# Will this change to a Trainium2 kernel pass its check?

The kernel runs 3 model parts in a row (fnetb, mingru, cerebras) on the 8 cores of one Trainium2 chip. It is written with Tile and Bass and kept as a source tree under src/, which a build step joins into one file. The check builds it, runs it in the instruction-level simulator with the race detector on, and compares the outputs with a reference. The source before the change passes.

## The change

~~~diff
--- a/src/cerebras/keys.py
+++ b/src/cerebras/keys.py
@@ -11,11 +11,9 @@
             i, part = divmod(self.n, 3)
             w, at = c.stream.use(f"key{i}"), 4 + self.n % 4
             bank = ring.take(c, at)
-            for q in (0, 1):
-                for s in (0, 1):
-                    to = bank[:, 256 * q : 256 * q + 256].rearrange("p (f s n) -> p s f n", f=2, s=2)[:, s]
-                    lhsT = w[:, 2 * part + q, 128 * s : 128 * s + 128]
-                    ins = c.PE.matmul(to, lhsT=lhsT, rhs=c.mem["ident"][:].rearrange("p (f n) -> p f n", f=2), start=True, stop=True)
+            for s in range(4):
+                to = bank[:].rearrange("p (f s n) -> p s f n", f=4, s=4)[:, s]
+                ins = c.PE.matmul(to, lhsT=w[:, part, 128 * s : 128 * s + 128], rhs=c.mem["ident"][:].rearrange("p (f n) -> p f n", f=4), start=True, stop=True)
             v = c.pe.by(ins)
             c.holds(c.pe, bank, c.mem["ident"], c.stream.by_name[f"key{i}"].tensor)
             if part == 2:
--- a/src/cerebras/mix.py
+++ b/src/cerebras/mix.py
@@ -10,10 +10,10 @@
     c, mem, out = core, core.mem, core.bank[1]
     wait(c.PE, c.dve, ready)
     waits(c.PE, [t.now for t in c.cached])
-    for q in range(96):
-        for s in (0, 1):
-            lhsT, rhs = mem["values"][:, q, 128 * s : 128 * s + 128], mem["weights_t"][:, s, 2 * q : 2 * q + 2]
-            ins = c.PE.matmul(out[:, 2 * q : 2 * q + 2], lhsT=lhsT, rhs=rhs, start=False, stop=q == 95 and s == 1, skip_group_check=True)
+    for q in range(48):
+        for s in range(4):
+            lhsT, rhs = mem["values"][:, q, 128 * s : 128 * s + 128], mem["weights_t"][:, s, 4 * q : 4 * q + 4]
+            ins = c.PE.matmul(out[:, 4 * q : 4 * q + 4], lhsT=lhsT, rhs=rhs, start=False, stop=q == 47 and s == 3, skip_group_check=True)
     wait(c.DVE, c.pe, c.pe.by(ins))
     v = c.dve.by(c.DVE.tensor_copy(mem["mix_t"][:], out[:, 0:192]))
     c.holds(c.pe, *c.names("new_v", "spread", "values", "weights_t"), out)
--- a/src/cerebras/plan.py
+++ b/src/cerebras/plan.py
@@ -1,27 +1,27 @@
 from src.common.arena import BF, F32
 TENSORS = {
     "v_bias": ("const", 5440, (1, 384), BF), "o_bias": ("const", 6208, (1, 192), BF), "ones32": ("const", 6592, (128, 1), F32),
-    "parity": ("const", 6624, (128, 192), BF),
-    "flipped_keys": ("keys", 0, (128, 192, 128), BF), "values": ("values", 0, (128, 96, 256), BF),
+    "quarter": ("const", 6624, (128, 192), BF),
+    "flipped_keys": ("keys", 0, (128, 192, 128), BF), "values": ("values", 0, (128, 48, 512), BF),
     "row_in": ("act", 16896, (64, 768), BF), "rows_in": ("act", 23040, (64, 768), BF), "stat_in": ("act", 39584, (64, 8), F32),
-    "raw_in": ("act", 39616, (64, 12), F32), "all_mix": ("act", 25728, (128, 8, 192), BF),
+    "raw_in": ("act", 39616, (64, 12), F32), "all_mix": ("act", 6144, (128, 8, 192), BF),
     "all_x": ("act", 18432, (128, 8, 102), F32), "x_sent": ("act", 29600, (128, 102), F32), "h_t": ("act", 3072, (128, 12, 64), BF), "q_t": ("act", 4608, (128, 192), BF),
-    "k_t": ("act", 4992, (128, 192), BF), "qk": ("act", 5376, (128, 192), F32), "new_v": ("act", 24576, (64, 384), BF),
-    "spread": ("act", 25344, (64, 3, 64), BF), "scores": ("act", 0, (128, 192), F32), "weights": ("act", 768, (64, 384), F32),
-    "twice": ("act", 23040, (64, 3, 2, 128), BF), "weights_t": ("act", 37728, (128, 2, 192), BF), "mix_t": ("act", 38496, (128, 192), BF),
+    "k_t": ("act", 4992, (128, 192), BF), "qk": ("act", 5376, (128, 192), F32), "new_v": ("act", 36608, (64, 384), BF),
+    "spread": ("act", 37376, (64, 3, 64), BF), "scores": ("act", 0, (128, 192), F32), "weights": ("act", 768, (64, 384), F32),
+    "fourfold": ("act", 23040, (64, 3, 4, 128), BF), "weights_t": ("act", 34656, (128, 4, 192), BF), "mix_t": ("act", 36192, (128, 192), BF),
     "x_own": ("act", 28800, (128, 192), F32), "end_bias": ("act", 30368, (1, 192), BF),
     "x_slice": ("act", 30752, (128, 192), BF), "peak": ("act", 31136, (64, 16), F32), "y_own": ("act", 31200, (128, 192), BF),
     "wide_rows": ("act", 31584, (128, 1536), BF), "h2_t": ("act", 0, (128, 12, 128), BF), "hidden3": ("act", 3072, (128, 6, 128), BF),
     **{f"all_hidden{n}": ("act", 6144 + 4096 * n, (128, 8, 256), BF) for n in range(3)}, "all_y": ("act", 0, (128, 8, 192), BF),
 }
-def two_by_two(source):
-    return source.rearrange("b h s e -> (b h s e)").rearrange("(q p x) -> p q x", p=128, x=256)
+def by_fours(source):
+    return source.rearrange("b h s e -> (b h s e)").rearrange("(q p x) -> p q x", p=128, x=512)
 def keys(ins, first, last):
-    source = two_by_two(ins["cerebras_k_past"])
-    return [(f"key{i}", source[:, 6 * i : 6 * i + 6, :], (128, 6, 256), 2) for i in range(first, last)]
+    source = by_fours(ins["cerebras_k_past"])
+    return [(f"key{i}", source[:, 3 * i : 3 * i + 3, :], (128, 3, 512), 2) for i in range(first, last)]
 def values(ins, tensor, first, last, key):
-    source = two_by_two(ins["cerebras_v_past"])
-    return [(f"value{i}", source[:, 6 * i : 6 * i + 6, :], tensor, tensor[:, 6 * i : 6 * i + 6, :], key) for i in range(first, last)]
+    source = by_fours(ins["cerebras_v_past"])
+    return [(f"value{i}", source[:, 3 * i : 3 * i + 3, :], tensor, tensor[:, 3 * i : 3 * i + 3, :], key) for i in range(first, last)]
 def heads(ins):
     fours = lambda name: ins[name].rearrange("(k c p) d -> k p c d", p=128, c=4)
     return [(f"c{n}{k}", fours(f"cerebras_w_{n}")[k], (128, 4, 384), 2) for n in "qkv" for k in range(3)]
--- a/src/cerebras/prepare.py
+++ b/src/cerebras/prepare.py
@@ -2,10 +2,11 @@
 def build(core):
     c, V, mem = core, core.DVE, core.mem
     V.memset(mem["ones32"][:], 1.0)
-    v = c.dve.by(V.memset(mem["parity"][:], 0.0))
+    v = c.dve.by(V.memset(mem["quarter"][:], 0.0))
     wait(V, c.dve, v)
-    on = mem["parity"][:].rearrange("p (q f) -> p q f", f=2)
-    V.memset(on[0:64, :, 0], 1.0)
-    c.dve.by(V.memset(on[64:128, :, 1], 1.0))
-    c.holds(c.dve, *c.names("ones32", "parity"))
+    on = mem["quarter"][:].rearrange("p (q f) -> p q f", f=4)
+    for f in range(4):
+        ins = V.memset(on[32 * f : 32 * f + 32, :, f], 1.0)
+    c.dve.by(ins)
+    c.holds(c.dve, *c.names("ones32", "quarter"))
 
--- a/src/cerebras/weights.py
+++ b/src/cerebras/weights.py
@@ -15,10 +15,10 @@
     r, w = softmax.exponentials(c, c.bank[3][0:64, 0:384], c.bank[2][0:64, 0:3], mem["weights"], peak, ready, SCALE)
     wait(c.DVE, c.dve, r)
     wait(c.ACT, c.dve, r)
-    out, source = mem["twice"], mem["weights"][:].rearrange("p (i s n) -> p i s n", i=3, s=2)
+    out, source = mem["fourfold"], mem["weights"][:].rearrange("p (i s n) -> p i s n", i=3, s=4)
     for i in range(3):
-        to = out[:, i].rearrange("p s (f n) -> p s f n", f=2)
-        inp = source[:, i].unsqueeze(2).broadcast_to([64, 2, 2, 64])
+        to = out[:, i].rearrange("p s (f n) -> p s f n", f=4)
+        inp = source[:, i].unsqueeze(2).broadcast_to([64, 4, 4, 32])
         if i == 2:
             a = c.act.by(c.ACT.activation(to, inp, COPY, scale=peak[:, 6 + i : 7 + i]))
         else:
@@ -34,14 +34,16 @@
     c, mem = core, core.mem
     wait(c.PE, c.dve, d)
     wait(c.PE, c.act, a)
-    for s in (0, 1):
-        for i in range(3):
-            to = c.bank[0][:, 192 * s : 192 * s + 192].rearrange("p (b h) -> p h b", h=3)[:, i]
-            ins = c.PE.matmul(to, lhsT=mem["twice"][:, i, s, :], rhs=mem["ident"][0:64, 0:64], start=True, stop=True)
-    wait(c.DVE, c.pe, c.pe.by(ins))
-    mask = mem["parity"][:].unsqueeze(1).broadcast_to([128, 2, 192])
-    v = c.dve.by(c.DVE.tensor_tensor(mem["weights_t"][:], c.bank[0][:, 0:384].rearrange("p (s f) -> p s f", s=2), mask, op=A.mult))
-    c.holds(c.pe, *c.names("twice", "ident"), c.bank[0])
-    c.holds(c.dve, *c.names("weights_t", "parity"), c.bank[0])
+    mask = mem["quarter"][:].unsqueeze(1).broadcast_to([128, 2, 192])
+    for half, bank in enumerate((c.bank[0], c.bank[3])):
+        for s in (0, 1):
+            for i in range(3):
+                to = bank[:, 192 * s : 192 * s + 192].rearrange("p (b h) -> p h b", h=3)[:, i]
+                ins = c.PE.matmul(to, lhsT=mem["fourfold"][:, i, 2 * half + s, :], rhs=mem["ident"][0:64, 0:64], start=True, stop=True)
+        wait(c.DVE, c.pe, c.pe.by(ins))
+        out = mem["weights_t"][:, 2 * half : 2 * half + 2, :]
+        v = c.dve.by(c.DVE.tensor_tensor(out, bank[:, 0:384].rearrange("p (s f) -> p s f", s=2), mask, op=A.mult))
+    c.holds(c.pe, *c.names("fourfold", "ident"), c.bank[0], c.bank[3])
+    c.holds(c.dve, *c.names("weights_t", "quarter"), c.bank[0], c.bank[3])
     return v
 
~~~

## Review

The change regroups the cerebras key and value caches from 256-wide to 512-wide rows and moves several tiles in plan.py. Which files make up src/, so that the readers and writers of these tiles can be found?

~~~text
$ wc -l src/*
    1 src/NAME
  206 src/build.py
    3 src/cerebras/config.py
   43 src/cerebras/dense.py
   11 src/cerebras/finish.py
   44 src/cerebras/heads.py
   32 src/cerebras/intake.py
   29 src/cerebras/keys.py
   27 src/cerebras/mix.py
   28 src/cerebras/out.py
   32 src/cerebras/plan.py
   10 src/cerebras/prepare.py
   33 src/cerebras/scores.py
   46 src/cerebras/weights.py
   38 src/cerebras/widen.py
   25 src/common/arena.py
   36 src/common/columns.py
   23 src/common/consts.py
   53 src/common/core.py
   67 src/common/exchange.py
   30 src/common/flip.py
   55 src/common/norm.py
    7 src/common/project.py
   12 src/common/ready.py
    7 src/common/ring.py
   18 src/common/rsqrt.py
    8 src/common/shared.py
   27 src/common/softmax.py
   86 src/common/stream.py
   44 src/common/sums.py
   21 src/common/tick.py
   18 src/fnetb/angles.py
   19 src/fnetb/columns.py
    3 src/fnetb/config.py
   22 src/fnetb/down.py
   35 src/fnetb/finish.py
   17 src/fnetb/plan.py
   34 src/fnetb/tables.py
   30 src/fnetb/tokens.py
   28 src/fnetb/up.py
   17 src/main.py
   63 src/mingru/carry.py
    4 src/mingru/config.py
   48 src/mingru/gates.py
   17 src/mingru/out.py
   23 src/mingru/plan.py
   16 src/mingru/scan.py
   27 src/mingru/sides.py
   24 src/mingru/trail.py
   28 src/mingru/up.py
   26 src/plan.py
  162 src/schedule.py
 1763 total
~~~

The listing showed 51 source files, with src/schedule.py at 162 lines. What does the second half of the schedule issue, after the first 80 lines?

~~~text
$ cat -n src/schedule.py | sed -n '81,160p'
81	    wait(c.ACT, c.dve, kept[1])
82	    c.keys.flip("aaa")
83	    warm(c, 20)
84	    scaled = norm.scale(c, pieces, False, v)
85	    flipped = flip(c, mem["xt1"], scaled, mingru.GAIN)
86	    warm(c, 12)
87	    ready = sums.share(c, 1, mem["xt1"], flipped)
88	    c.links.to_root(0, lambda r: gather[128 * r : 128 * r + 128, :], mem["keep"][:])
89	    c.holds(c.pool, mem["keep"], gather)
90	    c.holds(c.dve, mem["keep"])
91	    c.holds(c.act, mem["keep"])
92	    preload(c, F.Sigmoid)
93	    gates.forget_and_feed(c, mem["xt1"], 0, ready[0])
94	    begun = sides.begin(c, mem["xt1"])
95	    gates.forget_and_feed(c, mem["xt1"], 1, ready[1])
96	    joined = carry.join(c, scan.ends(c))
97	    sided = sides.end(c, mem["xt1"], begun)
98	    carry.exchange(c, joined)
99	    c.stream.pump()
100	    prepared = trail.prepare(c, sided)
101	    c.keys.flip("aaaaaaaaaaaa")
102	    counts = trail.trail(c, carry.combine(c, carry.receive(c)), prepared)
103	    warm(c, 10)
104	    c.stream.pump()
105	    product = lambda s: out.product(c, s, "go", 6, lambda f: (c.dve, counts[s, f]), "out_bias")
106	    sums.send(c, 2, product(1))
107	    product(0)
108	def gated_part(c):
109	    mem = c.mem
110	    c.keys.flip("aaaaaa")
111	    summed = sums.receive(c, 2)
112	    c.stream.pump()
113	    ready = turn_over(c, 2, summed, mingru.EPS, False, mem["xt0"], mingru.MLP_GAIN, keep=mem["keep"], flips="aaaa", idle=12)
114	    counts = gated.up(c, mem["xt0"], ready)
115	    c.stream.pump()
116	    product = lambda s: out.product(c, s, "md", 8, lambda f: (c.dve, counts[f // 2, s]))
117	    sums.send(c, 3, product(1))
118	    product(0)
119	def hand_over(c):
120	    summed = sums.receive(c, 3)
121	    a, d = sums.copy(c, 0, c.mem["keep"], [n for _, n in summed])
122	    wait(c.POOL, c.act, a)
123	    wait(c.POOL, c.dve, d)
124	    keep = c.mem["keep"]
125	    c.stream.pump()
126	    v = c.links.fan_out(c.links.rows, c.mem["row_in"][:], lambda r: keep[64 * (r % 2) : 64 * (r % 2) + 64, :])
127	    c.marks["rows"] = (c.pool, v)
128	    c.sliced = c.links.fan_out(c.links.slices, c.mem["x_slice"][:], lambda r: keep[:, 192 * (r % 4) : 192 * (r % 4) + 192])
129	    c.holds(c.pool, *c.names("keep", "row_in", "x_slice"))
130	    return v
131	def attention(c, arrived, gather):
132	    mem = c.mem
133	    prepare.build(c)
134	    c.links.to_root(1, lambda r: gather[128 * r : 128 * r + 128, :], mem["keep"][:])
135	    c.holds(c.pool, mem["keep"])
136	    c.stream.pump()
137	    while c.keys.n < BANKS:
138	        c.keys.flip("ad"[c.keys.n % 2])
139	        c.stream.pump()
140	    normalized = intake.normalize(c, arrived)
141	    warm(c, 24)
142	    ready = intake.flip(c, normalized)
143	    warm(c, 12)
144	    q, k = heads.query_and_key(c, ready)
145	    v = heads.value(c)
146	    preload(c, F.Exp)
147	    multiplied = scores.multiply(c, q, k)
148	    scored = scores.cached(c, c.keys, q)
149	    new = scores.new(c, multiplied)
150	    c.stream.pump()
151	    d, a, spread = weights.rows(c, scored, new)
152	    mix.new(c, spread, v)
153	    mixed = mix.cached(c, weights.columns(c, d, a))
154	    preload(c, F.Gelu_apprx_tanh)
155	    mix.exchange(c, mixed)
156	def dense_part(c, gathers):
157	    output.exchange(c, output.project(c))
158	    c.holds(c.pool, gathers[1])
159	    c.stream.pump()
160	    warm(c, 90)
~~~

The listing showed src/common/arena.py at 25 lines, the likely place of the tile offsets. What unit do the offsets of plan.py have, and what guards a tile that overlaps another?

~~~text
$ cat -n src/common/arena.py | sed -n '1,25p'
1	from concourse import mybir
2	BF, F32 = mybir.dt.bfloat16, mybir.dt.float32
3	REGION = {"const": (0, 7168), "keys": (7168, 49152), "values": (56320, 49152), "ring": (105472, 67584), "act": (173056, 39744)}
4	END = 212800
5	class Arena:
6	    def __init__(self, nc):
7	        self.nc, self.base = nc, -(-nc.sbuf_base // 32) * 32
8	        nc.alloc_sbuf_tensor("arena", [128, END], mybir.dt.uint8)
9	        self.banks = [nc.alloc_psum_tensor(f"bank{i}", [128, 512], F32) for i in range(8)]
10	        self.at = {}
11	    def place(self, name, region, offset, shape, dtype=BF):
12	        start, size = REGION[region]
13	        n = 2 if dtype == BF else 4
14	        for d in shape[1:]:
15	            n *= d
16	        assert offset + n <= size, (name, offset + n, size)
17	        assert offset % 32 == 0, name
18	        t = self.nc.alloc_sbuf_tensor_at(name, list(shape), dtype, offset=self.base + start + offset)
19	        self.at[name] = t
20	        return t
21	    def plan(self, table):
22	        for name, row in table.items():
23	            self.place(name, *row)
24	    def __getitem__(self, name):
25	        return self.at[name]
~~~

schedule.py lines 152-155 showed mix.new, mix.cached and mix.exchange. Which engine and waits carry them?

~~~text
$ cat -n src/cerebras/mix.py | sed -n '1,27p'
1	from src.common.tick import wait, waits
2	def new(core, spread, valued):
3	    c, mem = core, core.mem
4	    wait(c.PE, c.dve, spread)
5	    wait(c.PE, c.act, valued)
6	    for i in range(3):
7	        to = c.bank[1][:, 0:192].rearrange("p (b h) -> p h b", h=3)[:, i]
8	        c.PE.matmul(to, lhsT=mem["new_v"][:, 128 * i : 128 * i + 128], rhs=mem["spread"][:, i, :], start=i == 0, stop=False, skip_group_check=True)
9	def cached(core, ready):
10	    c, mem, out = core, core.mem, core.bank[1]
11	    wait(c.PE, c.dve, ready)
12	    waits(c.PE, [t.now for t in c.cached])
13	    for q in range(96):
14	        for s in (0, 1):
15	            lhsT, rhs = mem["values"][:, q, 128 * s : 128 * s + 128], mem["weights_t"][:, s, 2 * q : 2 * q + 2]
16	            ins = c.PE.matmul(out[:, 2 * q : 2 * q + 2], lhsT=lhsT, rhs=rhs, start=False, stop=q == 95 and s == 1, skip_group_check=True)
17	    wait(c.DVE, c.pe, c.pe.by(ins))
18	    v = c.dve.by(c.DVE.tensor_copy(mem["mix_t"][:], out[:, 0:192]))
19	    c.holds(c.pe, *c.names("new_v", "spread", "values", "weights_t"), out)
20	    c.holds(c.dve, mem["mix_t"], out)
21	    return v
22	def exchange(core, mixed):
23	    c, mem = core, core.mem
24	    waits(c.POOL, [c.links.sent.now, c.links.lent.now])
25	    wait(c.POOL, c.dve, mixed)
26	    c.links.gather(c.links.mix, mem["all_mix"][:], mem["mix_t"][:])
27	    c.holds(c.pool, mem["mix_t"], mem["all_mix"])
~~~

arena.py lines 11-20 showed byte offsets within a region, checked for size and 32-byte multiples only. Which banks and waits does weights.py use before its changed lines?

~~~text
$ cat -n src/cerebras/weights.py | sed -n '1,46p'
1	from concourse import mybir
2	from src.common import softmax
3	from src.common.tick import wait
4	from src.cerebras.config import SCALE
5	A = mybir.AluOpType
6	COPY = mybir.ActivationFunctionType.Copy
7	def rows(core, scored, new):
8	    c, mem, peak = core, core.mem, core.mem["peak"]
9	    wait(c.PE, c.dve, scored)
10	    for i in range(3):
11	        lhsT = mem["scores"][:].rearrange("p (b h) -> p h b", h=3)[:, i]
12	        ins = c.PE.transpose(c.bank[3][0:64, 128 * i : 128 * i + 128], lhsT, mem["ident32"][:])
13	    v = c.pe.by(ins)
14	    ready = [(c.pe, v), (c.pe, new)]
15	    r, w = softmax.exponentials(c, c.bank[3][0:64, 0:384], c.bank[2][0:64, 0:3], mem["weights"], peak, ready, SCALE)
16	    wait(c.DVE, c.dve, r)
17	    wait(c.ACT, c.dve, r)
18	    out, source = mem["twice"], mem["weights"][:].rearrange("p (i s n) -> p i s n", i=3, s=2)
19	    for i in range(3):
20	        to = out[:, i].rearrange("p s (f n) -> p s f n", f=2)
21	        inp = source[:, i].unsqueeze(2).broadcast_to([64, 2, 2, 64])
22	        if i == 2:
23	            a = c.act.by(c.ACT.activation(to, inp, COPY, scale=peak[:, 6 + i : 7 + i]))
24	        else:
25	            d = c.dve.by(c.DVE.tensor_scalar(to, inp, peak[:, 6 + i : 7 + i], None, op0=A.mult))
26	    wait(c.DVE, c.dve, w)
27	    for i in range(3):
28	        s = c.dve.by(c.DVE.tensor_scalar(mem["spread"][:, i, :], mem["ident"][0:64, 0:64], peak[:, 12 + i : 13 + i], None, op0=A.mult))
29	    c.holds(c.pe, *c.names("scores", "ident32"), c.bank[3])
30	    c.holds(c.act, mem["weights"], peak, out, c.bank[3])
31	    c.holds(c.dve, mem["weights"], peak, out, *c.names("spread", "ident"), c.bank[2], c.bank[3])
32	    return d, a, s
33	def columns(core, d, a):
34	    c, mem = core, core.mem
35	    wait(c.PE, c.dve, d)
36	    wait(c.PE, c.act, a)
37	    for s in (0, 1):
38	        for i in range(3):
39	            to = c.bank[0][:, 192 * s : 192 * s + 192].rearrange("p (b h) -> p h b", h=3)[:, i]
40	            ins = c.PE.matmul(to, lhsT=mem["twice"][:, i, s, :], rhs=mem["ident"][0:64, 0:64], start=True, stop=True)
41	    wait(c.DVE, c.pe, c.pe.by(ins))
42	    mask = mem["parity"][:].unsqueeze(1).broadcast_to([128, 2, 192])
43	    v = c.dve.by(c.DVE.tensor_tensor(mem["weights_t"][:], c.bank[0][:, 0:384].rearrange("p (s f) -> p s f", s=2), mask, op=A.mult))
44	    c.holds(c.pe, *c.names("twice", "ident"), c.bank[0])
45	    c.holds(c.dve, *c.names("weights_t", "parity"), c.bank[0])
46	    return v
~~~

schedule.py lines 120-129 showed the fan out of row_in and x_slice by c.links. How do c.links write to other cores, and what holds a sender until the receiver's bytes are free?

~~~text
$ cat -n src/common/exchange.py | sed -n '1,67p'
1	from concourse.libnrt import PhysicalAddress
2	from concourse.replica_groups import get_dma_mask_from_physical, logical_to_physical_core_id
3	from src.common.tick import Tick, wait
4	ARMS = 128
5	def route(arm, rank):
6	    there = PhysicalAddress.from_phys(logical_to_physical_core_id(arm.logical - arm.logical % 8 + rank))
7	    return dict(pid=there.pnc, routing_id=there.rid, dma_engine_mask=get_dma_mask_from_physical(arm.pa.phys, there.phys))
8	def engines(to):
9	    return bin(to["dma_engine_mask"]).count("1")
10	class Links:
11	    def __init__(self, core):
12	        tick = lambda name: Tick(core.tc, name, fresh=True)
13	        self.core = core
14	        self.sent, self.lent, self.cast, self.read = (tick(n) for n in ("sent", "lent", "cast", "read"))
15	        self.pair, self.shared = ([tick(f"{n}{e}") for e in range(4)] for n in ("pair", "shared"))
16	        self.ends, self.mix, self.x = (tick(n) for n in ("ends_in", "mix_in", "x_in"))
17	        self.hidden = [tick(f"hidden_in{n}") for n in range(3)]
18	        self.rows, self.slices = tick("rows_in"), tick("slices_in")
19	        self.hello = tick("hello")
20	        self.root = [tick(f"root{i}") for i in range(3)]
21	        self.reads = dict.fromkeys(range(8), 0)
22	    def to_pair(self, arrived, read, theirs, mine):
23	        c = self.core
24	        for arm in c.POOL.switch_core_id(n=ARMS):
25	            c.POOL.remote_dma(theirs, mine, arrived.sem, read.sem, **route(arm, arm.logical % 8 ^ 1))
26	        arrived.arrives(16)
27	        read.arrives(16)
28	        return c.pool.by(c.POOL.nop())
29	    def gather(self, arrived, theirs, mine, settle=True):
30	        c, G = self.core, self.core.POOL
31	        G.remote_dma_broadcast_einops(theirs, mine, arrived.sem, self.cast.sem, repeat="R p f -> S p R f")
32	        self.cast.arrives(G.remote_dma_broadcast_local_sem_inc)
33	        arrived.arrives(16)
34	        if settle:
35	            wait(G, *self.cast.now)
36	        c.pool.by(G.nop())
37	    def arms(self, send, landed):
38	        c, after = self.core, dict(self.reads)
39	        for arm in c.POOL.switch_core_id(n=ARMS):
40	            rank = arm.logical % 8
41	            sent = send(arm, rank)
42	            after[rank] = self.reads[rank] + sent
43	            if sent:
44	                c.POOL.wait_ge(self.read.sem, after[rank])
45	            landed(rank)
46	        self.reads = after
47	        return c.pool.by(c.POOL.nop())
48	    def transfer(self, arm, rank, arrived, theirs, mine):
49	        to = route(arm, rank)
50	        self.core.POOL.remote_dma(theirs, mine, arrived.sem, self.read.sem, **to)
51	        return engines(to)
52	    def fan_out(self, arrived, theirs, mine):
53	        G, transfer = self.core.POOL, self.transfer
54	        send = lambda arm, rank: sum(transfer(arm, r, arrived, theirs, mine(r)) for r in range(8)) if rank == 0 else 0
55	        return self.arms(send, lambda rank: G.wait_ge(arrived.sem, 16 if rank < 4 else 8))
56	    def to_root(self, i, theirs, mine):
57	        G, arrived = self.core.POOL, self.root[i]
58	        send = lambda arm, rank: self.transfer(arm, 0, arrived, theirs(rank), mine)
59	        return self.arms(send, lambda rank: G.wait_ge(arrived.sem, 96) if rank == 0 else None)
60	    def greet(self):
61	        c, t = self.core, self.core.mem["hello"]
62	        v = c.dve.by(c.DVE.memset(t[:, 0:8], 0.0))
63	        wait(c.POOL, c.dve, v)
64	        send = lambda arm, rank: self.transfer(arm, rank ^ 1, self.hello, t[:, 8:16], t[:, 0:8])
65	        self.arms(send, lambda rank: c.POOL.wait_ge(self.hello.sem, 16))
66	        c.holds(c.dve, t)
67	        c.holds(c.pool, t)
~~~

keys.py, weights.py and mix.py show the 4-way permutation lines up, bh = 4q + f; exchange.py line 31 writes all_mix on peers without any receiver wait. Hazards: all_mix at 6144, weights_t at 34656, bank 3 reuse. arena.py line 3 gave the act region 39744 bytes. Which rows of the plans place tiles in the act region, in every file of src/?

~~~text
$ grep -rnE '"(act|const|values|keys)", *[0-9]|"act"' src
src/common/arena.py:3:REGION = {"const": (0, 7168), "keys": (7168, 49152), "values": (56320, 49152), "ring": (105472, 67584), "act": (173056, 39744)}
src/common/core.py:11:        self.pe, self.act, self.dve, self.pool = (Tick(tc, n) for n in ("pe", "act", "dve", "pool"))
src/common/shared.py:3:    "xt0": ("act", 0, (128, 2, 6, 128), BF), "xt1": ("act", 3072, (128, 2, 6, 128), BF), "hidden": ("act", 6144, (128, 12, 256), BF),
src/common/shared.py:4:    "send": ("act", 12288, (128, 768), BF), "rows": ("act", 13824, (128, 768), BF), "keep": ("act", 15360, (128, 768), BF),
src/common/shared.py:5:    **{f"recv{e}": ("act", 16896 + 1536 * e, (128, 768), BF) for e in range(4)},
src/common/shared.py:6:    "stat": ("act", 39424, (128, 8), F32), "raw": ("act", 39456, (128, 12), F32), "spare": ("act", 39520, (128, 8), F32),
src/common/shared.py:7:    "square_sums": ("act", 39552, (128, 2), F32),
src/common/consts.py:5:    "ident32": ("const", 0, (128, 128), F32), "ident": ("const", 512, (128, 128), BF), "ones": ("const", 1984, (1, 128), BF), "hello": ("const", 2240, (128, 16), BF),
src/common/columns.py:5:PLAN = {"cols": ("const", 1024, (128, 112), F32), "vecs": ("const", 1472, (112, 128), BF)}
src/fnetb/plan.py:4:    "cos_t": ("values", 0, (128, 2, 1024), BF), "sin_t": ("values", 4096, (128, 2, 1024), BF), "x_cols": ("values", 8192, (128, 8, 384), BF),
src/fnetb/plan.py:5:    "angles": ("values", 14336, (128, 8, 512), BF), "x_rows": ("values", LATER, (128, 768), BF), "mixed": ("values", LATER + 3072, (128, 3, 512), BF),
src/fnetb/plan.py:7:    "wide": ("values", LATER + 9216, (128, 768), F32), "gain_row": ("act", 23040, (1, 768), BF), "bias_row": ("act", 24576, (1, 768), BF),
src/fnetb/plan.py:8:    "down_bias": ("const", 2304, (1, 768), BF),
src/mingru/plan.py:9:    "carry": ("values", LATER + 23264, (128, 2, 6), F32), "step_t": ("act", 35680, (12, 128), F32), "steps_t": ("act", 31584, (12, 8, 128), F32), "opened": ("act", 3072, (128, 2, 256), BF),
src/mingru/plan.py:10:    "forget_bias": ("const", 5376, (128, 12), F32), "out_bias": ("const", 3840, (1, 768), BF),
src/cerebras/plan.py:3:    "v_bias": ("const", 5440, (1, 384), BF), "o_bias": ("const", 6208, (1, 192), BF), "ones32": ("const", 6592, (128, 1), F32),
src/cerebras/plan.py:4:    "parity": ("const", 6624, (128, 192), BF),
src/cerebras/plan.py:5:    "flipped_keys": ("keys", 0, (128, 192, 128), BF), "values": ("values", 0, (128, 96, 256), BF),
src/cerebras/plan.py:6:    "row_in": ("act", 16896, (64, 768), BF), "rows_in": ("act", 23040, (64, 768), BF), "stat_in": ("act", 39584, (64, 8), F32),
src/cerebras/plan.py:7:    "raw_in": ("act", 39616, (64, 12), F32), "all_mix": ("act", 25728, (128, 8, 192), BF),
src/cerebras/plan.py:8:    "all_x": ("act", 18432, (128, 8, 102), F32), "x_sent": ("act", 29600, (128, 102), F32), "h_t": ("act", 3072, (128, 12, 64), BF), "q_t": ("act", 4608, (128, 192), BF),
src/cerebras/plan.py:9:    "k_t": ("act", 4992, (128, 192), BF), "qk": ("act", 5376, (128, 192), F32), "new_v": ("act", 24576, (64, 384), BF),
src/cerebras/plan.py:10:    "spread": ("act", 25344, (64, 3, 64), BF), "scores": ("act", 0, (128, 192), F32), "weights": ("act", 768, (64, 384), F32),
src/cerebras/plan.py:11:    "twice": ("act", 23040, (64, 3, 2, 128), BF), "weights_t": ("act", 37728, (128, 2, 192), BF), "mix_t": ("act", 38496, (128, 192), BF),
src/cerebras/plan.py:12:    "x_own": ("act", 28800, (128, 192), F32), "end_bias": ("act", 30368, (1, 192), BF),
src/cerebras/plan.py:13:    "x_slice": ("act", 30752, (128, 192), BF), "peak": ("act", 31136, (64, 16), F32), "y_own": ("act", 31200, (128, 192), BF),
src/cerebras/plan.py:14:    "wide_rows": ("act", 31584, (128, 1536), BF), "h2_t": ("act", 0, (128, 12, 128), BF), "hidden3": ("act", 3072, (128, 6, 128), BF),
src/cerebras/plan.py:15:    **{f"all_hidden{n}": ("act", 6144 + 4096 * n, (128, 8, 256), BF) for n in range(3)}, "all_y": ("act", 0, (128, 8, 192), BF),
~~~

exchange.py lines 29-36 showed that gather waits for its own cast when settle is set. How do sums.send, sums.receive and sums.share order the cores against each other before attention?

~~~text
$ cat -n src/common/sums.py | sed -n '1,44p'
1	from src.common.tick import wait
2	def product(core, s, terms):
3	    c, counts = core, []
4	    for h in (0, 1):
5	        for i, (lhsT, rhs, ready) in enumerate(terms):
6	            if ready:
7	                wait(c.PE, *ready)
8	            ins = c.PE.matmul(c.bank[2 * s + h][:, 0:384], lhsT=lhsT, rhs=rhs(h), start=i == 0, stop=i == len(terms) - 1)
9	        counts.append(c.pe.by(ins))
10	    c.holds(c.pe, c.bank[2 * s], c.bank[2 * s + 1])
11	    return counts
12	def copy(core, s, out, counts):
13	    c = core
14	    wait(c.ACT, c.pe, counts[0])
15	    a = c.act.by(c.ACT.copy(out[:, 0:384], c.bank[2 * s][:, 0:384]))
16	    wait(c.DVE, c.pe, counts[1])
17	    d = c.dve.by(c.DVE.tensor_copy(out[:, 384:768], c.bank[2 * s + 1][:, 0:384]))
18	    c.holds(c.act, out, c.bank[2 * s])
19	    c.holds(c.dve, out, c.bank[2 * s + 1])
20	    return a, d
21	def send(core, e, counts):
22	    c, out, into = core, core.mem["send"], core.mem[f"recv{e}"]
23	    for eng in (c.ACT, c.DVE):
24	        wait(eng, *c.links.sent.now)
25	    a, d = copy(c, 1, out, counts)
26	    wait(c.POOL, c.act, a)
27	    wait(c.POOL, c.dve, d)
28	    c.links.to_pair(c.links.pair[e], c.links.sent, into[:], out[:])
29	    c.holds(c.pool, into, out)
30	def receive(core, e):
31	    c, counts, came = core, [], core.mem[f"recv{e}"]
32	    wait(c.PE, *c.links.pair[e].now)
33	    for h in (0, 1):
34	        ins = c.PE.matmul(c.bank[h][:, 0:384], lhsT=c.mem["ident"][:], rhs=came[:, 384 * h : 384 * h + 384], start=False, stop=True, skip_group_check=True)
35	        counts.append((c.pe, c.pe.by(ins)))
36	    c.holds(c.pe, came, c.mem["ident"], c.bank[0], c.bank[1])
37	    return counts
38	def share(core, e, xt, ready):
39	    c = core
40	    for tick, n in ready:
41	        wait(c.POOL, tick, n)
42	    c.links.to_pair(c.links.shared[e], c.links.lent, xt[:, 1], xt[:, 0])
43	    c.holds(c.pool, xt)
44	    return [ready, [c.links.shared[e].now]]
~~~

weights.py lines 15-25 showed exponentials reading bank 3 before the tiles d and a count. Which engine reads bank 3 inside softmax, and is each read before those counts?

~~~text
$ cat -n src/common/softmax.py | sed -n '1,27p'
1	from concourse import mybir
2	from src.common.tick import wait
3	A, EXP = mybir.AluOpType, mybir.ActivationFunctionType.Exp
4	def exponentials(core, scores, more, weights, small, ready, scale):
5	    c, V = core, core.DVE
6	    for tick, n in ready:
7	        wait(V, tick, n)
8	    v = c.dve.by(V.tensor_reduce(small[:, 0:3], scores.rearrange("p (i s) -> p i s", i=3), axis=mybir.AxisListType.X, op=A.max))
9	    wait(V, c.dve, v)
10	    v = c.dve.by(V.tensor_tensor(small[:, 0:3], small[:, 0:3], more, op=A.max))
11	    wait(V, c.dve, v)
12	    v = c.dve.by(V.tensor_scalar(small[:, 3:6], small[:, 0:3], -scale, None, op0=A.mult))
13	    wait(V, c.dve, v)
14	    w = c.dve.by(V.scalar_tensor_tensor(small[:, 9:12], more, scale, small[:, 3:6], op0=A.mult, op1=A.add))
15	    wait(c.ACT, c.dve, v)
16	    for i in range(3):
17	        at = slice(128 * i, 128 * i + 128)
18	        c.ACT.activation(weights[:, at], scores[:, at], EXP, bias=small[:, 3 + i : 4 + i], scale=scale, accum_out=small[:, 6 + i : 7 + i])
19	    wait(c.ACT, c.dve, w)
20	    a = c.act.by(c.ACT.activation(small[:, 9:12], small[:, 9:12], EXP))
21	    wait(V, c.act, a)
22	    v = c.dve.by(V.tensor_tensor(small[:, 6:9], small[:, 6:9], small[:, 9:12], op=A.add))
23	    wait(V, c.dve, v)
24	    v = c.dve.by(V.reciprocal(small[:, 6:9], small[:, 6:9]))
25	    wait(V, c.dve, v)
26	    w = c.dve.by(V.tensor_tensor(small[:, 12:15], small[:, 9:12], small[:, 6:9], op=A.mult))
27	    return v, w
~~~

shared.py line 3 puts hidden at act 6144, and 12 * 256 * 2 = 6144 bytes reach 12288, so all_mix at 6144-9216 now lies inside it; mingru steps_t and step_t (31584-36192) overlap weights_t (34656-36192). What does carry.py settle between cores and for those two tiles?

~~~text
$ cat -n src/mingru/carry.py | sed -n '1,63p'
1	from concourse import bass, mybir
2	from src.common import ring
3	from src.common.tick import wait
4	A = mybir.AluOpType
5	def in_order(core, tile, width):
6	    half = core.rank % 2
7	    flat = tile[:].rearrange("p s c -> p (s c)")
8	    return flat[:, bass.ds(half * width, width)], flat[:, bass.ds((1 - half) * width, width)]
9	def join(core, v):
10	    c, V, step = core, core.DVE, core.mem["step"]
11	    first, second = in_order(c, c.mem["last"], 12)
12	    two = lambda ap: ap.rearrange("p (k f) -> p k f", k=2)
13	    wait(V, c.dve, v)
14	    v = c.dve.by(V.tensor_tensor(two(step[:]), two(first), second[:, 0:6].unsqueeze(1).broadcast_to([128, 2, 6]), op=A.mult))
15	    wait(V, c.dve, v)
16	    v = c.dve.by(V.tensor_tensor(step[:, 6:12], step[:, 6:12], second[:, 6:12], op=A.add))
17	    c.holds(c.dve, step, c.mem["last"])
18	    return v
19	def exchange(core, v):
20	    c, mem = core, core.mem
21	    bank = ring.take(c, 7)
22	    wait(c.PE, c.dve, v)
23	    w = c.pe.by(c.PE.transpose(bank[0:12, 0:128], mem["step"][:], mem["ident32"][:]))
24	    wait(c.DVE, c.pe, w)
25	    v = c.dve.by(c.DVE.tensor_copy(mem["step_t"][:], bank[0:12, 0:128]))
26	    ring.done(c, 7, c.dve)
27	    wait(c.POOL, c.dve, v)
28	    c.links.gather(c.links.ends, mem["steps_t"][:], mem["step_t"][:])
29	    c.holds(c.pe, *c.names("step", "ident32"), bank)
30	    c.holds(c.dve, mem["step_t"])
31	    c.holds(c.pool, mem["step_t"])
32	def receive(core):
33	    c, mem = core, core.mem
34	    bank = ring.take(c, 7)
35	    wait(c.PE, *c.links.ends.now)
36	    for r in range(8):
37	        ins = c.PE.transpose(bank[:, 12 * r : 12 * r + 12], mem["steps_t"][:, r, :], mem["ident32"][0:12, 0:12])
38	    c.holds(c.pe, mem["steps_t"], mem["ident32"], bank)
39	    return c.pe.by(ins)
40	def combine(core, received):
41	    c, V, out = core, core.DVE, core.mem["carries"]
42	    steps = c.bank[7][:, 0:96].rearrange("p (r k) -> p r k", r=8)
43	    both = lambda g, at: steps[:, 2 * g : 2 * g + 2, at : at + 6]
44	    slot = lambda g: out[:, g, :].rearrange("p (h c) -> p h c", h=2)
45	    V.memset(out[:, 0, :], 0.0)
46	    wait(V, c.pe, received)
47	    v = c.dve.by(V.tensor_copy(slot(1), both(0, 6)))
48	    for g in (1, 2):
49	        wait(V, c.dve, v)
50	        v = c.dve.by(V.tensor_tensor(slot(g + 1), slot(g), both(g, 0), op=A.mult))
51	        wait(V, c.dve, v)
52	        v = c.dve.by(V.tensor_tensor(slot(g + 1), slot(g + 1), both(g, 6), op=A.add))
53	    ring.done(c, 7, c.dve)
54	    wait(V, c.dve, v)
55	    entering = out[:].rearrange("p g c -> p (g c)")[:, bass.ds(c.rank * 6, 6)]
56	    first, second = in_order(c, c.mem["carry"], 6)
57	    ends, _ = in_order(c, c.mem["last"], 12)
58	    V.tensor_copy(first, entering)
59	    v = c.dve.by(V.tensor_tensor(second, entering, ends[:, 0:6], op=A.mult))
60	    wait(V, c.dve, v)
61	    v = c.dve.by(V.tensor_tensor(second, second, ends[:, 6:12], op=A.add))
62	    c.holds(c.dve, out, *c.names("carry", "last"))
63	    return v
~~~

shared.py line 3 gives hidden the bytes that all_mix now takes on each receiving core. Which lines of src/ write or read hidden, besides the tile names that merely contain the word?

~~~text
$ grep -rnE '"hidden"|links\.(mix|rows|slices|root|x|ends)|to_root|fan_out|gather\(' src
src/schedule.py:88:    c.links.to_root(0, lambda r: gather[128 * r : 128 * r + 128, :], mem["keep"][:])
src/schedule.py:126:    v = c.links.fan_out(c.links.rows, c.mem["row_in"][:], lambda r: keep[64 * (r % 2) : 64 * (r % 2) + 64, :])
src/schedule.py:128:    c.sliced = c.links.fan_out(c.links.slices, c.mem["x_slice"][:], lambda r: keep[:, 192 * (r % 4) : 192 * (r % 4) + 192])
src/schedule.py:134:    c.links.to_root(1, lambda r: gather[128 * r : 128 * r + 128, :], mem["keep"][:])
src/common/shared.py:3:    "xt0": ("act", 0, (128, 2, 6, 128), BF), "xt1": ("act", 3072, (128, 2, 6, 128), BF), "hidden": ("act", 6144, (128, 12, 256), BF),
src/common/exchange.py:29:    def gather(self, arrived, theirs, mine, settle=True):
src/common/exchange.py:52:    def fan_out(self, arrived, theirs, mine):
src/common/exchange.py:56:    def to_root(self, i, theirs, mine):
src/fnetb/down.py:11:            ins = mm(out, mem["hidden"][:, f, at], w[f // 2][:, f % 2, columns], start=f == 0, stop=s == 1 and f == 11)
src/fnetb/down.py:18:    c.holds(c.pe, mem["hidden"], c.bank[2 * s], c.bank[2 * s + 1])
src/fnetb/up.py:8:    c, hidden, done = core, core.mem["hidden"], []
src/mingru/trail.py:20:            ins = V.scalar_tensor_tensor(mem["hidden"][:, f, at], mem["product"][:, f, at], mem["carry"][:, s, f : f + 1], mem["state"][:, f, at], op0=A.mult, op1=A.add)
src/mingru/trail.py:22:    c.holds(c.dve, *c.names("product", "state", "carry", "hidden"))
src/mingru/up.py:21:            ins = c.DVE.tensor_tensor(mem["hidden"][:, 2 * p : 2 * p + 2, tokens(slot)], two(bank[:, 256:512]), two(mem["opened"][:, r, :]), op=A.mult)
src/mingru/up.py:27:    c.holds(c.dve, mem["opened"], mem["hidden"])
src/mingru/out.py:7:        terms.append((mem["hidden"][:, f, at], lambda h, f=f: w[f // 2][:, f % 2, 384 * h : 384 * h + 384], ready(f)))
src/mingru/out.py:13:    c.holds(c.pe, mem["hidden"])
src/mingru/carry.py:28:    c.links.gather(c.links.ends, mem["steps_t"][:], mem["step_t"][:])
src/mingru/carry.py:35:    wait(c.PE, *c.links.ends.now)
src/cerebras/mix.py:26:    c.links.gather(c.links.mix, mem["all_mix"][:], mem["mix_t"][:])
src/cerebras/widen.py:9:        wait(eng, *c.links.x.now)
src/cerebras/dense.py:24:        c.links.gather(c.links.hidden[n], theirs[:], mine, settle=n == 2)
src/cerebras/finish.py:9:    c.links.to_root(2, lambda r: mem["all_y"][:, r, :], mem["y_own"][:])
src/cerebras/out.py:9:    wait(c.PE, *c.links.mix.now)
src/cerebras/out.py:26:    c.links.gather(c.links.x, mem["all_x"][:], x[:])
~~~

The grep of hidden showed mingru/out.py line 7 as the reader in the last md products. Which engine carries those reads, and is anything sent to other cores after them?

~~~text
$ cat -n src/mingru/out.py | sed -n '1,17p'
1	from src.common import sums
2	def product(core, s, name, chunks, ready, bias=None):
3	    c, mem = core, core.mem
4	    w = [c.stream.use(f"{name}{k}") for k in range(chunks // 2)]
5	    at, terms = slice(128 * s, 128 * s + 128), []
6	    for f in range(chunks):
7	        terms.append((mem["hidden"][:, f, at], lambda h, f=f: w[f // 2][:, f % 2, 384 * h : 384 * h + 384], ready(f)))
8	    if s == 0:
9	        terms.append((mem["ident"][:], lambda h: mem["keep"][:, 384 * h : 384 * h + 384], None))
10	        if bias:
11	            terms.append((mem["ones"][:], lambda h: mem[bias][:, 384 * h : 384 * h + 384], c.late.now))
12	    counts = sums.product(c, s, terms)
13	    c.holds(c.pe, mem["hidden"])
14	    if s == 0:
15	        c.stream.free(*(f"{name}{k}" for k in range(chunks // 2)))
16	        c.holds(c.pe, *c.names("ident", "keep"), *(c.names(bias, "ones") if bias else ()))
17	    return counts
~~~

mingru/out.py line 7 shows PE reading hidden; the later fan_out reaches all cores, but from rank 0 alone (schedule.py 126-128, exchange.py 54); the rule the simulator applies to a write from another core is unread. hidden begins at 6144 with 2 * 256 = 512 bytes per chunk, so the 8 md chunks cover 6144-10240 and all_mix covers 6144-9216. Does the check report that unordered write and read?

## Verdict

1. The change puts four positions of one (batch, head) pair in each 512-wide cache row, with four pairs in each block q, and moves act tiles.
2. Layout closes: keys.py, weights.py and mix.py agree on pair 4q + f and position s * 32 + n.
3. Bank 3 closes: softmax.py 8 and 18 read it ahead of counts d and a, which PE awaits (weights.py 35-36).
4. weights_t overlaps steps_t and step_t (mingru/plan.py 9). Both are finished locally: PE reads steps_t after all ends (carry.py 35-37), and gather waits for its cast (exchange.py 35).
5. Heaviest: all_mix moves from 25728 to 6144, under hidden (shared.py 3). PE reads hidden in the md products (mingru/out.py 7), product(0) after the last pair send (schedule.py 117-118). Peers write all_mix with no receiver wait (exchange.py 31). The meeting of all cores, carry.py 28-35, comes earlier. Afterwards a sender awaits rows from rank 0 (exchange.py 54-55), and rank 0 alone awaits the 96 of to_root (59). A sender other than rank 0 is thus not ordered behind the product(0) of a third core that is not rank 0 either. At 25728 the tile found was bias_row (fnetb/plan.py 7), likely finished before that meeting.
6. Open: the detector's rule for remote writes was not read; it likely reports this pair.

Forecast: data race.

## The check

~~~text
tile_stack_fnetb_mingru_cerebras.py: 50 modules, 1609 lines
E   concourse.bass_interp.WorkerRaceCondition: Worker process crashed during simulation: 2 (exit code 1), 3 (exit code 1), 4 (exit code 1), 6 (exit code 1), 7 (exit code 1), 8 (exit code 1)
E   Worker 2 raised bass_rust.RaceCondition: Multi-core race on timed_kernel/all_mix_151: prior op issued by core 1, current op issued by core 4 (detected on core 1)
E   WRITE(timed_kernel/all_mix_151) without proper synchronization with prior op READ(timed_kernel/hidden_102) which is core 1 PE instruction #1055, but this WRITE is only synchronized with core 1 PE instructions through #1042.
E   Prior Instruction I-4880 :  PE Matmult out=[dt.float32@bank1_set:[[512, 128], [1, 384]]] in=[dt.bfloat16@timed_kernel/md1_3548_set+1152:[[1536, 128], [1, 384]], dt.bfloat16@timed_kernel/hidden_102_set+768:[[3072, 128], [1, 128]]] start_tensor_calc=False stop_tensor_calc=False tile_size=(128, 128) tile_position=(0, 0)  layer=timed_kernel
E   Current Instruction I-6918 :  PL RemoteDMABroadcastHostgenTriggerAnt wait:S[dve]>=169 out=[dt.bfloat16@timed_kernel/all_mix_151_set:[[1536, 128], [1, 1536]]] in=[dt.bfloat16@timed_kernel/mix_t_164_set:[[192, 128], [1, 192]]] contiguous_bytes=384 remote_sem=158 remote_sem_name=mix_in local_sem_update=SyncUpdate(sync_type='semaphore', id=147, ant_name='cast', update_mode='sem-add-imm', update_value=16, update_reg=None) src_stride_d=0 src_stride_i=262144 src_stride_j=0 dst_stride_s=384 dst_stride_i=262144 dst_stride_j=0 dim_i=128 dim_j=1 dst_shared=False cce=0 cce_dtype=0 replica_group_size=8 port_peer_only=False  layer=timed_kernel
E   Prior READ AP: PhysicalAccessPattern(ap=[[3072, 128], [1, 128]], offset=768, dtype=dt.bfloat16, dynamic_ap_info=None, memref='timed_kernel/hidden_102', memsetref='timed_kernel/hidden_102_set', shape_register=None, bass_ap=None)
E   Current WRITE AP: PhysicalAccessPattern(ap=[[1536, 128], [1, 192]], offset=768, dtype=dt.bfloat16, dynamic_ap_info=None, memref='timed_kernel/all_mix_151', memsetref='timed_kernel/all_mix_151_set', shape_register=None, bass_ap=None)
E   Shadow view of prior READ:306
E   Shadow view of current WRITE:2070
E   Prior Instruction Traceback:
E     File "test_sim_stack_fnetb_mingru_cerebras.py", line 1161, in test_tile_stack_fnetb_mingru_cerebras
E       _rtest()
E     File "test_sim_stack_fnetb_mingru_cerebras.py", line 867, in test_tile_stack_fnetb_mingru_cerebras
E       _ret = tile_stack_fnetb_mingru_cerebras_kernel(tc, ins, outs)
E     File "src/main.py:17, in tile_stack_fnetb_mingru_cerebras_kernel
E       schedule__run(tc, ins, outs)
E     File "src/schedule.py:23, in schedule__run
E       schedule__gated_part(c)
E     File "src/schedule.py:118, in schedule__gated_part
E       product(0)
E     File "src/schedule.py:116, in <lambda>
E       product = lambda s: mingru_out__product(c, s, "md", 8, lambda f: (c.dve, counts[f // 2, s]))
E     File "src/mingru/out.py:12, in mingru_out__product
E       counts = common_sums__product(c, s, terms)
E     File "src/common/sums.py:8, in common_sums__product
E       ins = c.PE.matmul(c.bank[2 * s + h][:, 0:384], lhsT=lhsT, rhs=rhs(h), start=i == 0, stop=i == len(terms) - 1)
E   Current Instruction Traceback:
E     File "test_sim_stack_fnetb_mingru_cerebras.py", line 1161, in test_tile_stack_fnetb_mingru_cerebras
E       _rtest()
E     File "test_sim_stack_fnetb_mingru_cerebras.py", line 867, in test_tile_stack_fnetb_mingru_cerebras
E       _ret = tile_stack_fnetb_mingru_cerebras_kernel(tc, ins, outs)
E     File "src/main.py:17, in tile_stack_fnetb_mingru_cerebras_kernel
E       schedule__run(tc, ins, outs)
E     File "src/schedule.py:24, in schedule__run
E       schedule__attention(c, schedule__hand_over(c), gathers[1])
E     File "src/schedule.py:155, in schedule__attention
E       cerebras_mix__exchange(c, mixed)
E     File "src/cerebras/mix.py:26, in cerebras_mix__exchange
E       c.links.gather(c.links.mix, mem["all_mix"][:], mem["mix_t"][:])
E     File "src/common/exchange.py:31, in gather
E       G.remote_dma_broadcast_einops(theirs, mine, arrived.sem, self.cast.sem, repeat="R p f -> S p R f")
E     File "concourse/bass.py", line 830, in remote_dma_broadcast_einops
E   (The other workers' errors are in this exception's `raised`, and on stderr.)
1 failed
~~~

## Finding the cause

The check did report the remote write of all_mix on core 1 against PE's read of hidden. Offset 26112 follows fourfold, 23040 + 3 * 4 * 128 * 2, and a 3072-byte all_mix there ends at 29184, inside x_own at 28800. Who writes and reads x_own and all_mix in src/?

~~~text
$ grep -rnE 'x_own|all_mix|bias_row|fourfold' src
src/fnetb/tables.py:32:    c.holds(c.pe, *c.names("ones", "gain_row", "bias_row"), *c.bank[4:8])
src/fnetb/tables.py:33:    c.holds(c.act, *c.names("gain_rows", "bias_rows"))
src/fnetb/plan.py:6:    "gain_rows": ("values", LATER + 6144, (128, 768), BF), "bias_rows": ("values", LATER + 7680, (128, 768), BF),
src/fnetb/plan.py:7:    "wide": ("values", LATER + 9216, (128, 768), F32), "gain_row": ("act", 23040, (1, 768), BF), "bias_row": ("act", 24576, (1, 768), BF),
src/fnetb/finish.py:9:    wide, keep, gain, bias = c.names("wide", "keep", "gain_rows", "bias_rows")
src/plan.py:18:    vectors = (("gain_row", "fnetb_g_b0"), ("bias_row", "fnetb_b_b0"), ("down_bias", "fnetb_b_m0down"), ("out_bias", "mingru_b_o"))
src/cerebras/mix.py:26:    c.links.gather(c.links.mix, mem["all_mix"][:], mem["mix_t"][:])
src/cerebras/mix.py:27:    c.holds(c.pool, mem["mix_t"], mem["all_mix"])
src/cerebras/plan.py:7:    "raw_in": ("act", 39616, (64, 12), F32), "all_mix": ("act", 6144, (128, 8, 192), BF),
src/cerebras/plan.py:11:    "fourfold": ("act", 23040, (64, 3, 4, 128), BF), "weights_t": ("act", 34656, (128, 4, 192), BF), "mix_t": ("act", 36192, (128, 192), BF),
src/cerebras/plan.py:12:    "x_own": ("act", 28800, (128, 192), F32), "end_bias": ("act", 30368, (1, 192), BF),
src/cerebras/finish.py:7:    v = c.dve.by(c.DVE.tensor_tensor(mem["y_own"][:], c.bank[0][:, 0:192], mem["x_own"][:], op=A.add))
src/cerebras/finish.py:10:    c.holds(c.dve, *c.names("x_own", "y_own"), c.bank[0])
src/cerebras/weights.py:18:    out, source = mem["fourfold"], mem["weights"][:].rearrange("p (i s n) -> p i s n", i=3, s=4)
src/cerebras/weights.py:42:                ins = c.PE.matmul(to, lhsT=mem["fourfold"][:, i, 2 * half + s, :], rhs=mem["ident"][0:64, 0:64], start=True, stop=True)
src/cerebras/weights.py:46:    c.holds(c.pe, *c.names("fourfold", "ident"), c.bank[0], c.bank[3])
src/cerebras/out.py:12:        lhsT = mem["all_mix"][:, 2 * g : 2 * g + 2, :].rearrange("p r (b h) -> p h (r b)", h=3)[:, i]
src/cerebras/out.py:16:    c.holds(c.pe, *c.names("ident", "x_slice", "ones", "o_bias", "all_mix"), c.bank[0])
src/cerebras/out.py:24:    c.dve.by(c.DVE.tensor_copy(mem["x_own"][:], out))
src/cerebras/out.py:27:    c.holds(c.dve, x, mem["x_own"], c.bank[0])
~~~

shared.py lines 5-7 were seen through a grep alone. Does shared.py hold any other act tile between 26112 and 29568?

~~~text
$ cat -n src/common/shared.py | sed -n '1,8p'
1	from src.common.arena import BF, F32
2	PLAN = {
3	    "xt0": ("act", 0, (128, 2, 6, 128), BF), "xt1": ("act", 3072, (128, 2, 6, 128), BF), "hidden": ("act", 6144, (128, 12, 256), BF),
4	    "send": ("act", 12288, (128, 768), BF), "rows": ("act", 13824, (128, 768), BF), "keep": ("act", 15360, (128, 768), BF),
5	    **{f"recv{e}": ("act", 16896 + 1536 * e, (128, 768), BF) for e in range(4)},
6	    "stat": ("act", 39424, (128, 8), F32), "raw": ("act", 39456, (128, 12), F32), "spare": ("act", 39520, (128, 8), F32),
7	    "square_sums": ("act", 39552, (128, 2), F32),
8	}
~~~

fnetb/plan.py lines 7-8 were seen through a grep alone, with bias_row at act 24576. Does fnetb/plan.py place another tile in act bytes 26112-29568?

~~~text
$ cat -n src/fnetb/plan.py | sed -n '1,17p'
1	from src.common.arena import BF, F32
2	LATER = 24576
3	TENSORS = {
4	    "cos_t": ("values", 0, (128, 2, 1024), BF), "sin_t": ("values", 4096, (128, 2, 1024), BF), "x_cols": ("values", 8192, (128, 8, 384), BF),
5	    "angles": ("values", 14336, (128, 8, 512), BF), "x_rows": ("values", LATER, (128, 768), BF), "mixed": ("values", LATER + 3072, (128, 3, 512), BF),
6	    "gain_rows": ("values", LATER + 6144, (128, 768), BF), "bias_rows": ("values", LATER + 7680, (128, 768), BF),
7	    "wide": ("values", LATER + 9216, (128, 768), F32), "gain_row": ("act", 23040, (1, 768), BF), "bias_row": ("act", 24576, (1, 768), BF),
8	    "down_bias": ("const", 2304, (1, 768), BF),
9	}
10	def tables(ins):
11	    return [(f"{t}_d", ins[f"fnetb_{t}_d"].rearrange("(c p) d -> p c d", p=128), (128, 3, 768), 3) for t in ("cos", "sin")]
12	def up(ins):
13	    w = ins["fnetb_w_m0up"]
14	    return [(f"fup{k}", w[128 * k : 128 * k + 128, :], (128, 1536), 2) for k in range(6)]
15	def down(ins):
16	    w = ins["fnetb_w_m0down"].rearrange("(k c p) d -> k p c d", p=128, c=2)
17	    return [(f"fdown{k}", w[k], (128, 2, 768), 2) for k in range(6)]
~~~

dense.py line 24 sends to all_hidden after ready, whose origin in widen was not read. Does widen.py use act bytes 26112-29184 or order dense behind x?

~~~text
$ cat -n src/cerebras/widen.py | sed -n '1,38p'
1	from src.common import norm
2	from src.common.arena import BF
3	from src.common.flip import gained
4	from src.common.tick import wait
5	from src.cerebras.config import EPS, MLP_BIAS, MLP_GAIN
6	def normalize(core):
7	    c, mem, x, rows = core, core.mem, core.mem["all_x"], core.mem["wide_rows"]
8	    for eng in (c.DVE, c.ACT):
9	        wait(eng, *c.links.x.now)
10	    v = norm.aggregate(c, x[:, :, 96:102], EPS, True)
11	    wait(c.ACT, c.dve, v)
12	    wait(c.DVE, c.dve, v)
13	    ready = [None] * 4
14	    for i in (0, 1):
15	        for j, scale, tick in ((2 + i, norm.on_act, c.act), (i, norm.on_dve, c.dve)):
16	            to = rows[:, 384 * j : 384 * j + 384].rearrange("p (r d) -> p r d", r=2)
17	            ready[j] = (tick, scale(c, to, x[:, 2 * j : 2 * j + 2, 0:96].bitcast(BF), True))
18	    for tick in (c.dve, c.act):
19	        c.holds(tick, x, rows, mem["stat"])
20	    return ready
21	def flip(core, ready):
22	    c, mem, flipped = core, core.mem, {}
23	    for j in (0, 2, 1, 3):
24	        wait(c.PE, *ready[j])
25	        for i in range(3):
26	            at = 384 * j + 128 * i
27	            ins = c.PE.matmul(c.bank[j][:, 128 * i : 128 * i + 128], lhsT=mem["wide_rows"][:, at : at + 128], rhs=mem["ident"][:], start=True, stop=True)
28	        flipped[j] = c.pe.by(ins)
29	    for j in range(4):
30	        eng, tick = (c.ACT, c.act) if j >= 2 else (c.DVE, c.dve)
31	        wait(eng, c.pe, flipped[j])
32	        for i in range(3):
33	            k = 3 * j + i
34	            ins = gained(c, j >= 2, mem["h2_t"][:, k, :], c.bank[j][:, 128 * i : 128 * i + 128], c.columns.col(MLP_GAIN, k), c.columns.col(MLP_BIAS, k))
35	        tick.by(ins)
36	        c.holds(tick, mem["h2_t"], mem["cols"], c.bank[j])
37	    c.holds(c.pe, *c.names("wide_rows", "ident"), *c.bank[0:4])
38	    return [c.dve.now, c.act.now]
~~~

The x_own grep showed one writer, out.py line 24, and one reader, finish.py line 7; shared.py places nothing in act between 23040 and 39424, and fnetb/plan.py's tiles there are gain_row and bias_row; widen.py line 9 awaits x. Does all_mix at 26112 clear the reported pair?

The message names core 4's write of all_mix (mix.py 26, exchange.py 31) against core 1's PE read of hidden in product(0) (schedule.py 118, mingru/out.py 12). The write was ordered behind PE instruction 1042 of core 1, the read is 1055. The change moved all_mix from act 25728 to 6144, where hidden starts (shared.py 3). The meeting of all cores at carry.py 28-35 precedes that read, and exchange.py 31 waits for no receiver. At 26112 all_mix starts where fourfold ends (23040 + 3072) and ends at 29184. It then covers the first 384 bytes of x_own (28800), which is written at out.py 24 after the wait at line 21 for PE, whose matmuls awaited mix at line 9.

~~~diff
--- a/src/cerebras/plan.py
+++ b/src/cerebras/plan.py
@@ -4,7 +4,7 @@
     "quarter": ("const", 6624, (128, 192), BF),
     "flipped_keys": ("keys", 0, (128, 192, 128), BF), "values": ("values", 0, (128, 48, 512), BF),
     "row_in": ("act", 16896, (64, 768), BF), "rows_in": ("act", 23040, (64, 768), BF), "stat_in": ("act", 39584, (64, 8), F32),
-    "raw_in": ("act", 39616, (64, 12), F32), "all_mix": ("act", 6144, (128, 8, 192), BF),
+    "raw_in": ("act", 39616, (64, 12), F32), "all_mix": ("act", 26112, (128, 8, 192), BF),
     "all_x": ("act", 18432, (128, 8, 102), F32), "x_sent": ("act", 29600, (128, 102), F32), "h_t": ("act", 3072, (128, 12, 64), BF), "q_t": ("act", 4608, (128, 192), BF),
     "k_t": ("act", 4992, (128, 192), BF), "qk": ("act", 5376, (128, 192), F32), "new_v": ("act", 36608, (64, 384), BF),
     "spread": ("act", 37376, (64, 3, 64), BF), "scores": ("act", 0, (128, 192), F32), "weights": ("act", 768, (64, 384), F32),
~~~

The check likely passes: the write of mix no longer meets hidden, no other tile found at 26112-29184 is in use when peers write, and x_own is written after the last read of all_mix. A remaining fault would likely come from another moved tile.

~~~text
tile_stack_fnetb_mingru_cerebras.py: 50 modules, 1609 lines
Relative error of output 0 in the simulator: 3.646e-03
Relative error of output 1 in the simulator: 6.246e-03
Relative error of output 2 in the simulator: 7.350e-03
1 passed
~~~

## Why

The change moved all_mix in src/cerebras/plan.py from act offset 25728 to 6144, where hidden begins (src/common/shared.py line 3). Peers write all_mix through the gather at src/cerebras/mix.py line 26, which waits for no receiver. The first run reported a RaceCondition: core 4's write to all_mix against core 1's PE read of hidden, instruction 1055 in product(0) (src/schedule.py line 118), with the write ordered only behind PE instructions through 1042. That product is traced after the last pair send (line 117), and the later rows come from rank 0 alone. The second run, with only all_mix moved to 26112, passed, which isolates the placement.

Here the peers' write of all_mix failed over bytes of hidden read in product(0), traced after the last pair send, and held at 25728 and at 26112, both clear of hidden.

Read before the verdict: src/schedule.py:81-160, src/common/arena.py:1-25, src/cerebras/mix.py:1-27, src/cerebras/weights.py:1-46, src/common/exchange.py:1-67, src/common/sums.py:1-44, src/common/softmax.py:1-27, src/mingru/carry.py:1-63, src/mingru/out.py:1-17.
